# Will this change to a Trainium2 kernel pass its check?

The kernel runs 3 model parts in a row (whispe, codegen350, persimmon) on the 8 cores of one Trainium2 chip. It is written with Tile and Bass and kept as a source tree under src/, which a build step joins into one file. The check builds it, runs it in the instruction-level simulator with the race detector on, and compares the outputs with a reference. The source before the change passes.

## The change

~~~diff
--- a/src/codegen350/loads.py
+++ b/src/codegen350/loads.py
@@ -1,5 +1,5 @@
 from src.common.stream import by_chunk, chunked, gated
-BEHIND = {8: ["r_mix0"], 10: ["r_mix1"]}
+BEHIND = {8: ["r_mix0"], 11: ["r_h0"]}
 def loads(K):
     m, w = K.mem, lambda n: K.ins["codegen350_" + n]
     wu, wd = by_chunk(w("w_up")), w("w_down").rearrange("(k p) n -> p k n", p=128)
--- a/src/codegen350/order.py
+++ b/src/codegen350/order.py
@@ -13,13 +13,11 @@
     ffn.up(K, 0, 1)
     ffn.gelu(K, 0, 1)
     heads(K, 0)
-    fuse.chunk(K, 2)
     heads(K, 1)
-    for k in (3, 4):
-        fuse.upper(K, k)
     ffn.up(K, 1, 0)
     ffn.gelu(K, 1, 0)
-    for k in (5, 6):
+    K.pool.wait_ge(S.aug, 20)
+    for k in range(2, 8):
         fuse.upper(K, k)
     K.pe.wait_ge(S.rr, 4)
     K.pe.wait_ge(S.ev, 6)
@@ -31,7 +29,7 @@
     K.act.preload_act_table_set("exp_and_others")
     K.pe.wait_ge(S.ve, 2)
     scores.maxima_row(K, HEADS, 3, 1, on_dve=True)
-    for k in (3, 4, 5, 6):
+    for k in (2, 3, 4, 5):
         fuse.lower(K, k)
     ffn.hidden(K, 1, 0, 0)
     qkv.wait_heads(K)
@@ -46,7 +44,6 @@
     softmax.values(K, HEADS, 3, 1, 2)
     softmax.values(K, HEADS, 3, 1, 3)
     ffn.mixed(K, 1)
-    fuse.chunk(K, 7)
     ffn.hidden(K, 1, 1, 1)
     ffn.turn_mix(K, 1)
     scores.score_half(K, HEADS, 4, 0, 0, banks=(5, 6))
@@ -58,6 +55,8 @@
     scores.maxima_row(K, HEADS, 4, 0, on_dve=True)
     softmax.piece(K, HEADS, 4, 0, 0)
     softmax.piece(K, HEADS, 4, 0, 1)
+    for k in (6, 7):
+        fuse.lower(K, k)
     K.pool.wait_ge(S.r_p[3][1], exchange.HERE)
     before.deal(K, 2)
     softmax.values(K, HEADS, 4, 0, 0)
--- a/src/common/sems.py
+++ b/src/common/sems.py
@@ -9,7 +9,7 @@
     fo yq
     small col colv tab tp4 tq4
     rq sw t2 r1 rr vt vtt ve
-    sq fa fu bc br be bs bu
+    sq fa fb fu bc br be bs bu
     f3 y3
     sent sent_p0 sent_p1 sent_y got0 got0b got1 got20 got21 got22 got23 fin
 """.split()
--- a/src/persimmon/fuse.py
+++ b/src/persimmon/fuse.py
@@ -2,20 +2,26 @@
 from src.common.stream import landed
 from src.persimmon.config import load
 GAIN, BIAS, UP = 8, 16, 4
+ON_POOL = 4
 def upper(K, c):
     S, m = K.sem, K.mem
     j, u = divmod(c, 2)
-    K.act.wait_ge(*landed(K, load(f"wu{8 + c}")))
+    eng = K.act if c < ON_POOL else K.pool
+    eng.wait_ge(*landed(K, load(f"wu{8 + c}")))
     if c >= 4:
-        K.act.wait_ge(S.fu, c - 3)
-    K.act.activation(out=m.tmp3[:, c % 4, :], in_=m.wu3[:, 8 + c, :], func=ACT.Copy, scale=m.colb[:, u, GAIN + 4 + j : GAIN + 5 + j]).then_inc(S.fa, 1)
+        eng.wait_ge(S.fu, c - 3)
+    out, src, g1 = m.tmp3[:, c % 4, :], m.wu3[:, 8 + c, :], m.colb[:, u, GAIN + 4 + j : GAIN + 5 + j]
+    if c < ON_POOL:
+        K.act.activation(out=out, in_=src, func=ACT.Copy, scale=g1).then_inc(S.fa, 1)
+    else:
+        K.pool.tensor_scalar(out=out, in0=src, scalar1=g1, scalar2=None, op0=ALU.mult).then_inc(S.fb, 1)
 def lower(K, c):
     S, m = K.sem, K.mem
     j, u = divmod(c, 2)
     K.dve.wait_ge(*landed(K, load(f"wu{c}")))
     if c == 0:
         K.dve.wait_ge(S.zp, 3)
-    K.dve.wait_ge(S.fa, c + 1)
+    K.dve.wait_ge(*((S.fa, c + 1) if c < ON_POOL else (S.fb, c - ON_POOL + 1)))
     g0 = m.colb[:, u, GAIN + j : GAIN + j + 1]
     K.dve.scalar_tensor_tensor(out=m.w3[:, c, :], in0=m.wu3[:, c, :], scalar=g0, in1=m.tmp3[:, c % 4, :], op0=ALU.mult, op1=ALU.add).then_inc(S.fu, 1)
 def chunk(K, c):
--- a/src/persimmon/loads.py
+++ b/src/persimmon/loads.py
@@ -1,7 +1,7 @@
 from src.common.kit import row
 from src.common.stream import gated
 from src.persimmon.config import DOWN
-BEHIND = {1: ["r_mix2", "r_h0"], 7: ["r_h4"], 27: ["r_h5"]}
+BEHIND = {4: ["r_h4"], 24: ["r_h5"]}
 def loads(K):
     S, m, w = K.sem, K.mem, lambda n: K.ins["persimmon_" + n]
     wu = w("w_up").rearrange("(f j p u) n -> p (f j) u n", f=2, j=4, u=2)
--- a/src/persimmon/order.py
+++ b/src/persimmon/order.py
@@ -18,8 +18,6 @@
         if m == 7:
             before_out.add(K, 0)
             before_out.send(K, 0)
-    landed_rows(K, K.pool, (2,), K.sem.got0b)
-    landed_rows(K, K.pool, (3, 4), K.sem.got1)
     for n in range(4):
         for T in range(2):
             ffn.down_first(K, n, T)
@@ -29,6 +27,9 @@
             if n == 3 and T:
                 out.landed_on(K, K.dve, 0)
             ffn.down(K, n, T)
+        if n == 1:
+            landed_rows(K, K.pool, (2,), K.sem.got0b)
+            landed_rows(K, K.pool, (3, 4), K.sem.got1)
     for n in (2, 3):
         out.add(K, n)
         out.send(K, n)
--- a/src/schedule.py
+++ b/src/schedule.py
@@ -22,8 +22,8 @@
     vectors.small_loads(K)
     stream.stream(K, first.load("wo2"), whispe_weights[2:])
     stream.stream(K, first.load("xq0"), first_loads.own_tokens(K))
-    stream.stream(K, second.load("wq"), second_loads.loads(K))
-    stream.stream(K, third.load("wu0"), third_loads.loads(K))
+    stream.stream(K, second.load("wq"), second_loads.loads(K), depth=5)
+    stream.stream(K, third.load("wu0"), third_loads.loads(K), depth=5)
     K.sp.wait_ge(*quadnorm.arrived(K, 5))
     landed_rows(K, K.sp, (0, 1), K.sem.got0)
 def finish(K):
~~~

## Review

The diff moves fuse.upper and fuse.lower calls in src/codegen350/order.py and adds a Pool wait on S.aug of 20. What order do the calls stand in there, and what surrounds each moved call?

~~~text
$ cat -n src/codegen350/order.py | sed -n '1,80p'
1	from src.codegen350 import ffn, out, qkv
2	from src.codegen350.config import HEADS
3	from src.common import exchange, quadnorm, scores, softmax
4	from src.persimmon import fuse
5	from src.persimmon import norm as next_norm
6	from src.whispe import order as before
7	from src.whispe import out as before_out
8	def layer(K):
9	    S = K.sem
10	    ffn.up(K, 0, 0)
11	    ffn.gelu(K, 0, 0)
12	    quadnorm.turn(K, 4, 1)
13	    ffn.up(K, 0, 1)
14	    ffn.gelu(K, 0, 1)
15	    heads(K, 0)
16	    fuse.chunk(K, 2)
17	    heads(K, 1)
18	    for k in (3, 4):
19	        fuse.upper(K, k)
20	    ffn.up(K, 1, 0)
21	    ffn.gelu(K, 1, 0)
22	    for k in (5, 6):
23	        fuse.upper(K, k)
24	    K.pe.wait_ge(S.rr, 4)
25	    K.pe.wait_ge(S.ev, 6)
26	    K.pe.wait_ge(S.hs, 5)
27	    scores.score_half(K, HEADS, 3, 1, 0, banks=(5, 6))
28	    scores.score_half(K, HEADS, 3, 1, 1, after=12)
29	    ffn.up(K, 1, 1)
30	    ffn.gelu(K, 1, 1)
31	    K.act.preload_act_table_set("exp_and_others")
32	    K.pe.wait_ge(S.ve, 2)
33	    scores.maxima_row(K, HEADS, 3, 1, on_dve=True)
34	    for k in (3, 4, 5, 6):
35	        fuse.lower(K, k)
36	    ffn.hidden(K, 1, 0, 0)
37	    qkv.wait_heads(K)
38	    softmax.piece(K, HEADS, 3, 1, 0)
39	    softmax.piece(K, HEADS, 3, 1, 1)
40	    ffn.hidden(K, 1, 1, 0)
41	    softmax.values(K, HEADS, 3, 1, 0)
42	    softmax.piece(K, HEADS, 3, 1, 2)
43	    softmax.values(K, HEADS, 3, 1, 1)
44	    softmax.piece(K, HEADS, 3, 1, 3)
45	    ffn.hidden(K, 1, 0, 1)
46	    softmax.values(K, HEADS, 3, 1, 2)
47	    softmax.values(K, HEADS, 3, 1, 3)
48	    ffn.mixed(K, 1)
49	    fuse.chunk(K, 7)
50	    ffn.hidden(K, 1, 1, 1)
51	    ffn.turn_mix(K, 1)
52	    scores.score_half(K, HEADS, 4, 0, 0, banks=(5, 6))
53	    for n in range(2):
54	        for T in range(2):
55	            ffn.down(K, 1, n, T)
56	        ffn.deal(K, 1, n)
57	    scores.score_half(K, HEADS, 4, 0, 1, banks=(5, 6))
58	    scores.maxima_row(K, HEADS, 4, 0, on_dve=True)
59	    softmax.piece(K, HEADS, 4, 0, 0)
60	    softmax.piece(K, HEADS, 4, 0, 1)
61	    K.pool.wait_ge(S.r_p[3][1], exchange.HERE)
62	    before.deal(K, 2)
63	    softmax.values(K, HEADS, 4, 0, 0)
64	    softmax.values(K, HEADS, 4, 0, 1)
65	    ffn.mixed(K, 0)
66	    ffn.hidden(K, 0, 0, 0)
67	    ffn.hidden(K, 0, 0, 1)
68	    out.add(K, 1)
69	    next_norm.read(K)
70	    ffn.turn_mix(K, 0)
71	    ffn.hidden(K, 0, 1, 0)
72	    quadnorm.combine(K, 5)
73	    next_norm.finish(K)
74	    ffn.hidden(K, 0, 1, 1)
75	    ffn.down(K, 0, 0, 0)
76	    ffn.down(K, 0, 0, 1)
77	    quadnorm.turn(K, 5, 2)
78	    for T in range(2):
79	        ffn.down(K, 0, 1, T)
80	    fuse.bias_rows(K)
~~~

The layer order of lines 10-80 was shown: chunks 2 and 7 were fused whole at lines 16 and 49, chunks 3 to 6 split. From the new Pool wait in the diff: who increments S.aug, S.fa, S.fu and S.fb, who waits or clears them, and where do the tiles tmp3, wu3 and colb appear?

~~~text
$ grep -rnE '\baug\b|\bfa\b|\bfb\b|\bfu\b|tmp3|wu3|\bcolb\b|fuse\.' src
src/common/arena.py:17:A2, _ = lay(BASE, ("tmp3", [128, 4, 1024], BF), ("wide", [128, 2, 4, 128], BF))
src/common/arena.py:31:D, END_D = lay(END_C, ("wu3", [128, 16, 1024], BF))
src/common/arena.py:37:    ("veca", [9, 256], BF), ("vecb", [24, 256], BF), ("cola", [128, 4, 9], F32), ("colb", [128, 4, 24], F32),
src/common/vectors.py:41:    K.dve.tensor_copy(out=K.mem.colb[:], in_=src).then_inc(K.sem.colv, 1)
src/common/sems.py:4:    q qe aug
src/common/sems.py:12:    sq fa fu bc br be bs bu
src/whispe/order.py:40:    K.pe.wait_ge(K.sem.aug, 12)
src/whispe/order.py:119:            fuse.chunk(K, m // 2)
src/whispe/order.py:131:            fuse.columns(K)
src/whispe/ffn.py:17:            ffn.gelu(K, 4 * b + t, K.mem.colb[:, 2 + t % 2, t // 2 : t // 2 + 1], K.mem.hid[:, b % 2, t, :])
src/whispe/qkv.py:51:        K.pool.tensor_copy(out=apart[0:64, h, block(b)], in_=dst[heads(h), block(b)]).then_inc(S.aug, 1)
src/persimmon/fuse.py:10:        K.act.wait_ge(S.fu, c - 3)
src/persimmon/fuse.py:11:    K.act.activation(out=m.tmp3[:, c % 4, :], in_=m.wu3[:, 8 + c, :], func=ACT.Copy, scale=m.colb[:, u, GAIN + 4 + j : GAIN + 5 + j]).then_inc(S.fa, 1)
src/persimmon/fuse.py:18:    K.dve.wait_ge(S.fa, c + 1)
src/persimmon/fuse.py:19:    g0 = m.colb[:, u, GAIN + j : GAIN + j + 1]
src/persimmon/fuse.py:20:    K.dve.scalar_tensor_tensor(out=m.w3[:, c, :], in0=m.wu3[:, c, :], scalar=g0, in1=m.tmp3[:, c % 4, :], op0=ALU.mult, op1=ALU.add).then_inc(S.fu, 1)
src/persimmon/fuse.py:26:    src = m.colb[:, 0:2, BIAS : BIAS + 8].rearrange("p u r -> p r u").unsqueeze(3).broadcast_to([128, 8, 2, 32])
src/persimmon/fuse.py:40:                    m.bank(n)[32 * g : 32 * g + 32], lhsT=m.bcol[:, c, :], rhs=m.wu3[:, c, 512 * n : 512 * n + 512], start=s == 0, stop=s == 3
src/persimmon/fuse.py:53:    up = m.colb[:, 2:4, UP : UP + 4].rearrange("p v r -> p r v")
src/persimmon/norm.py:8:    K.pool.wait_ge(K.sem.aug, 20)
src/persimmon/order.py:7:    fuse.bias_sum(K)
src/persimmon/ffn.py:11:        K.pe.wait_ge(K.sem.fu, CHUNKS)
src/persimmon/loads.py:9:    gates = {0: [(S.fu, 8)], 1: [(S.fu, 8)], 2: [(S.q, 9), (S.tab, 1)], 3: [(S.q, 9)], 4: [(S.q, 9)], 5: [(S.q, 9)]}
src/persimmon/loads.py:11:        *[(m.wu3[:, c], wu[:, c // 2, c % 2]) for low in range(8) for c in (low, low + 8)],
src/codegen350/config.py:7:LOADS = "wq wk wv wo wu0 wu1 wu2 wu3 wd0 wd1 wd2 wd3".split()
src/codegen350/tables.py:6:    K.pool.wait_ge(S.aug, AUG0)
src/codegen350/order.py:16:    fuse.chunk(K, 2)
src/codegen350/order.py:19:        fuse.upper(K, k)
src/codegen350/order.py:23:        fuse.upper(K, k)
src/codegen350/order.py:35:        fuse.lower(K, k)
src/codegen350/order.py:49:    fuse.chunk(K, 7)
src/codegen350/order.py:80:    fuse.bias_rows(K)
src/codegen350/ffn.py:18:        ffn.gelu(K, NUMBER[b, pair] + e, K.mem.colb[:, 2 + e, 2 + pair : 3 + pair], K.mem.hid[:, b, m, :])
src/codegen350/qkv.py:41:        K.pool.wait_ge(S.aug, AUG0 + 4)
src/codegen350/qkv.py:58:            K.pool.tensor_copy(out=dst[0:64, h, block(b)], in_=src[heads(h), block(b)]).then_inc(S.aug, 1)
src/codegen350/qkv.py:69:    K.pe.wait_ge(K.sem.aug, AUG0 + 8)
~~~

From the calls of heads at lines 15 and 17 and of qkv at line 37: what does the rest of src/codegen350/order.py hold, beginning with line 80?

~~~text
$ cat -n src/codegen350/order.py | sed -n '80,130p'
80	    fuse.bias_rows(K)
81	    K.pool.wait_ge(*quadnorm.arrived(K, 5))
82	    for n in range(2):
83	        ffn.deal(K, 0, n)
84	    before_out.send(K, 0)
85	    before_out.send(K, 1)
86	    out.send(K, 1)
87	def heads(K, b):
88	    for x in qkv.ORDER:
89	        qkv.project(K, b, x)
90	        qkv.take(K, b, x)
91	    qkv.rotate(K, b, 0)
92	    qkv.turn_values(K, b)
93	    qkv.rotate(K, b, 1)
94	    qkv.split(K, b)
~~~

The grep listed every use: S.aug is raised in src/whispe/qkv.py line 51 and src/codegen350/qkv.py line 58, and src/persimmon/norm.py line 8 waits for 20. From that list: how many raises do split calls give?

~~~text
$ cat -n src/codegen350/qkv.py | sed -n '1,76p'
1	from src.codegen350.config import AUG0, CHUNKS, Q0, load
2	from src.common import quadnorm
3	from src.common.kit import ALU, BF, block, heads
4	from src.common.stream import landed
5	Q, KEYS, V = range(3)
6	T0 = 3
7	BANK = (2, 3, 4)
8	ORDER = (V, Q, KEYS)
9	def projected(b, x):
10	    return Q0 + 3 * b + ORDER.index(x) + 1
11	def project(K, b, x):
12	    S, m = K.sem, K.mem
13	    before = {(0, V): (S.ea, 6), (0, Q): (S.ea, 5), (0, KEYS): (S.ev, 5), (1, V): (S.ve, 1), (1, Q): (S.r1, 1), (1, KEYS): (S.r1, 2)}
14	    K.pe.wait_ge(*before[b, x])
15	    if x == ORDER[0]:
16	        K.pe.wait_ge(*quadnorm.arrived(K, 3 + b))
17	    w = (m.wq2, m.wk2, m.wv2)[x]
18	    K.pe.wait_ge(*landed(K, load(("wq", "wk", "wv")[x])))
19	    for c in range(CHUNKS):
20	        ins = K.pe.matmul(m.bank(BANK[x])[:, 0:256], lhsT=w[:, c, :], rhs=quadnorm.gathered(K, b, c), start=c == 0, stop=c == CHUNKS - 1)
21	    ins.then_inc(S.q, 1)
22	def take(K, b, x):
23	    S, m = K.sem, K.mem
24	    K.act.wait_ge(S.q, projected(b, x))
25	    src = m.bank(BANK[x])[:, 0:256]
26	    if x == V:
27	        if b:
28	            K.act.wait_ge(S.vtt, 1)
29	        K.act.copy(out=m.turn_v[:], in_=src).then_inc(S.vt, 1)
30	        return
31	    if b:
32	        K.act.wait_ge(S.sw, x + 1)
33	        K.act.wait_ge(S.t2, T0 + x + 1)
34	    K.act.copy(out=m.turn_q[:, x, :], in_=src).then_inc(S.rq, 1)
35	def rotate(K, b, x):
36	    S, m, n = K.sem, K.mem, 2 * b + x
37	    if n == 0:
38	        K.pool.wait_ge(S.colv, 3)
39	        K.dve.wait_ge(S.colv, 3)
40	    if n == 2:
41	        K.pool.wait_ge(S.aug, AUG0 + 4)
42	    swapped = m.bank(BANK[x])[:, 256:512]
43	    K.pe.wait_ge(S.rq, n + 1)
44	    K.pe.matmul(swapped, lhsT=m.swap[:], rhs=m.turn_q[:, x, :], start=True, stop=True).then_inc(S.sw, 1)
45	    K.pool.wait_ge(S.rq, n + 1)
46	    K.pool.tensor_tensor(out=m.turn_2[:, x, :], in0=m.turn_q[:, x, :], in1=m.cos[:, block(b)], op=ALU.mult).then_inc(S.t2, 1)
47	    K.dve.wait_ge(S.sw, n + 1)
48	    K.dve.tensor_tensor(out=m.turn_1[:, x, :], in0=swapped, in1=m.sin[:, block(b)], op=ALU.mult).then_inc(S.r1, 1)
49	    K.dve.wait_ge(S.r1, n + 1)
50	    K.dve.wait_ge(S.t2, T0 + n + 1)
51	    K.dve.tensor_tensor(out=(m.qn, m.kn)[x][:, block(b)], in0=m.turn_1[:, x, :], in1=m.turn_2[:, x, :], op=ALU.add).then_inc(S.rr, 1)
52	def split(K, b):
53	    S, m = K.sem, K.mem
54	    K.pool.wait_ge(S.t2, T0 + 2 * b + 2)
55	    for x, (src, dst) in enumerate(((m.qn, m.qa), (m.kn, m.ka))):
56	        K.pool.wait_ge(S.rr, 2 * b + x + 1)
57	        for h in range(2):
58	            K.pool.tensor_copy(out=dst[0:64, h, block(b)], in_=src[heads(h), block(b)]).then_inc(S.aug, 1)
59	def turn_values(K, b):
60	    S, m = K.sem, K.mem
61	    out = m.bank(BANK[V]).bitcast(BF)[:, 512:768]
62	    K.pe.wait_ge(S.vt, b + 1)
63	    for T in range(2):
64	        ins = K.pe.transpose(out[:, 128 * T : 128 * T + 128], m.turn_v[:, 128 * T : 128 * T + 128], m.ident[:])
65	    ins.then_inc(S.vtt, 1)
66	    K.act.wait_ge(S.vtt, b + 1)
67	    K.act.copy(out=m.v[:, 2 * b : 2 * b + 2, :, 0:64], in_=out.rearrange("p (T h c) -> p T h c", T=2, h=2)).then_inc(S.ve, 1)
68	def wait_heads(K):
69	    K.pe.wait_ge(K.sem.aug, AUG0 + 8)
~~~

From the grep hits at src/common/arena.py lines 17 and 31: which tiles lie on the same bytes as tmp3 and wu3, at which base, and with what sizes?

~~~text
$ cat -n src/common/arena.py | sed -n '1,75p'
1	from math import prod
2	from concourse import mybir
3	from src.common.kit import BF, F32
4	BASE, TOP = 16512, 229344
5	def lay(at, *rows):
6	    plan = {}
7	    for name, shape, dtype in rows:
8	        plan[name] = (shape, dtype, at)
9	        at += (prod(shape[1:]) * (4 if dtype == F32 else 2) + 31) // 32 * 32
10	    return plan, at
11	A, END_A = lay(
12	    BASE,
13	    ("x", [128, 6, 1024], BF), ("h1", [128, 8, 768], BF),
14	    ("wq1", [128, 8, 128], BF), ("wk1", [128, 8, 128], BF), ("wv1", [128, 8, 128], BF),
15	    ("bv1", [1, 128], BF), ("bo1", [1, 1024], BF),
16	)
17	A2, _ = lay(BASE, ("tmp3", [128, 4, 1024], BF), ("wide", [128, 2, 4, 128], BF))
18	A3, END_A3 = lay(BASE, ("wd3", [128, 8, 2048], BF))
19	B, END_B = lay(END_A, ("wo1", [128, 8, 1024], BF), ("wu1", [128, 8, 512], BF), ("wd1", [128, 4, 1024], BF))
20	B2, END_B2 = lay(
21	    END_A,
22	    ("w3", [128, 8, 1024], BF),
23	    ("turn_q", [128, 2, 256], BF), ("turn_1", [128, 2, 256], F32), ("turn_2", [128, 2, 256], F32), ("turn_v", [128, 256], BF),
24	    ("relu3", [128, 4, 256], F32), ("bd3", [1, 2048], BF), ("brow", [128, 1024], BF),
25	)
26	C, END_C = lay(
27	    END_B,
28	    ("wq2", [128, 8, 128], BF), ("wk2", [128, 8, 128], BF), ("wv2", [128, 8, 128], BF),
29	    ("wo2", [128, 1024], BF), ("wu2", [128, 8, 512], BF), ("wd2", [128, 4, 1024], BF),
30	)
31	D, END_D = lay(END_C, ("wu3", [128, 16, 1024], BF))
32	E, END_E = lay(
33	    END_D,
34	    ("ident", [128, 128], BF), ("ones", [128, 128], BF), ("sel", [128, 2, 32], BF),
35	    ("quad", [128, 4, 32], F32), ("mask_qk", [128, 128], BF), ("mask_kq", [128, 128], BF),
36	    ("swap", [128, 128], BF), ("s16", [128, 16], F32), ("s32", [128, 32], F32), ("half", [128, 1], F32),
37	    ("veca", [9, 256], BF), ("vecb", [24, 256], BF), ("cola", [128, 4, 9], F32), ("colb", [128, 4, 24], F32),
38	    ("bd12", [33, 1024], BF),
39	    ("vecq", [128, 256], BF), ("spread", [128, 128], BF), ("tableq", [128, 4, 256], BF),
40	    ("cos", [128, 512], BF), ("sin", [128, 512], BF), ("rcos", [128, 4, 16], BF), ("rsin", [128, 4, 16], BF),
41	    ("stat1", [128, 6, 2, 6], F32), ("mv1", [128, 6, 2], F32), ("rstd1", [128, 6], F32),
42	    ("qn", [128, 768], BF), ("kn", [128, 768], BF), ("qa", [128, 2, 768], BF), ("ka", [128, 2, 768], BF), ("v", [128, 6, 2, 65], BF),
43	    ("mcol", [128, 2, 4], BF), ("mpart", [128, 2, 2], BF), ("pT", [128, 4, 2, 256], BF), ("rsum", [128, 4], F32),
44	    ("mix", [128, 5, 2, 128], BF), ("mixT", [128, 2, 256], BF), ("mixg", [32, 3, 8, 128], BF), ("mixgT", [128, 2, 8, 32], BF), ("xq", [128, 3, 256], BF), ("z", [128, 3, 256], F32),
45	    ("stat", [128, 6, 6], F32), ("mv", [128, 6, 2], F32), ("var", [128, 6], F32), ("rstd", [128, 6], F32),
46	    ("cent", [128, 2, 256], F32), ("hq", [128, 2, 256], BF), ("hT", [128, 6, 256], BF),
47	    ("every", [128, 3, 8, 256], BF), ("hid", [128, 2, 4, 256], BF), ("part", [128, 2, 2, 1024], BF), ("pe", [128, 3, 2, 1024], BF),
48	    ("y", [128, 5, 256], BF), ("y3", [128, 4, 128], BF),
49	)
50	E1, _ = lay(E["mixg"][2], ("bcol", [128, 16, 32], BF), ("bup3", [128, 8], F32))
51	PRELUDE = ("s16", "s32")
52	assert A3["wd3"][2] + 6 * 4096 <= A["wq1"][2]
53	assert END_A3 <= END_A and END_B2 <= END_B and END_E <= TOP, (END_A3 - END_A, END_B2 - END_B, END_E - TOP)
54	class Arena:
55	    def __init__(self, nc, stack):
56	        stack.enter_context(nc.sbuf_tensor("arena", [128, TOP - BASE], mybir.dt.uint8))
57	        self.psum = stack.enter_context(nc.psum_tensor("banks", [128, 8 * 512], F32))
58	        self.placed = []
59	        for plan in (A, A2, A3, B, B2, C, D, E, E1):
60	            for name, (shape, dtype, at) in plan.items():
61	                t = nc.alloc_sbuf_tensor_at(name, shape, dtype, offset=at)
62	                setattr(self, name, t)
63	                if name not in PRELUDE:
64	                    self.placed.append(t)
65	    def bank(self, i, n=1):
66	        return self.psum[:, 512 * i : 512 * (i + n)]
~~~

The lines gave four S.aug raises per split, eight for both after AUG0, on Pool; tmp3 lies at BASE, under x and the start of wd3. Hazards open: tmp3 reuse, the colb read by Pool, fa/fb counts, Pool blocking on S.fu, landing counts, and the SP queue. From BEHIND in the diff: which loads now stand behind r_h4 and r_h5?

~~~text
$ cat -n src/persimmon/loads.py | sed -n '1,40p'
1	from src.common.kit import row
2	from src.common.stream import gated
3	from src.persimmon.config import DOWN
4	BEHIND = {1: ["r_mix2", "r_h0"], 7: ["r_h4"], 27: ["r_h5"]}
5	def loads(K):
6	    S, m, w = K.sem, K.mem, lambda n: K.ins["persimmon_" + n]
7	    wu = w("w_up").rearrange("(f j p u) n -> p (f j) u n", f=2, j=4, u=2)
8	    wd = w("w_down").rearrange("(k p) n -> p k n", p=128)
9	    gates = {0: [(S.fu, 8)], 1: [(S.fu, 8)], 2: [(S.q, 9), (S.tab, 1)], 3: [(S.q, 9)], 4: [(S.q, 9)], 5: [(S.q, 9)]}
10	    out = [
11	        *[(m.wu3[:, c], wu[:, c // 2, c % 2]) for low in range(8) for c in (low, low + 8)],
12	        *[
13	            (m.wd3[:, k, cols], wd[:, k, cols], *gates.get(k, [(S.zp, 3)]))
14	            for k in DOWN for cols in (slice(0, 1024), slice(1024, 2048))
15	        ],
16	        (m.bd3[:], row(w("b_down")), (S.dn, 12)),
17	    ]
18	    return gated(K, out, BEHIND)
~~~

The earlier lines showed imports of chunked, gated and landed from src/common/stream.py. From the depth=5 arguments in the diff: what does depth bound, how does BEHIND become a wait, and how are landing counts formed?

~~~text
$ cat -n src/common/stream.py | sed -n '1,75p'
1	from src.common.exchange import HERE
2	from src.common.sems import RING
3	def stream(K, first, loads, depth=RING):
4	    ring = K.sem.ring
5	    for k, (dst, src, *gates) in enumerate(loads, first):
6	        for gate in gates:
7	            K.sp.wait_ge(*gate)
8	        if k >= RING:
9	            K.sp.wait_ge(ring[k % RING], 16 * (k // RING))
10	        if k >= depth and depth < RING:
11	            K.sp.wait_ge(ring[(k - depth) % RING], 16 * ((k - depth) // RING + 1))
12	        K.sp.dma_start(out=dst, in_=src).then_inc(ring[k % RING], 16)
13	def gated(K, loads, behind):
14	    for at, arrivals in behind.items():
15	        loads[at] = (*loads[at], *((getattr(K.sem, name), HERE) for name in arrivals))
16	    return loads
17	def landed(K, k):
18	    return K.sem.ring[k % RING], 16 * (k // RING + 1)
19	def by_chunk(ap):
20	    return ap.rearrange("(j p u) n -> p j u n", j=4, u=2)
21	def chunked(t):
22	    return t.rearrange("p (j u) n -> p j u n", u=2)
~~~

The earlier lines did not show AUG0, the LOADS of persimmon, or the waits that name r_h0, r_h4, r_h5, r_mix0. From the diff's BEHIND and from AUG0 in src/codegen350/qkv.py line 1: where are they set, and where do Pool and SP wait?

~~~text
$ grep -rnE 'AUG0 =|LOADS|def load|DOWN =|AHEAD|r_h|r_mix|BEHIND|got0b|got1\b|K\.sp\.wait|depth|K\.pool\.wait_ge' src
src/schedule.py:27:    K.sp.wait_ge(*quadnorm.arrived(K, 5))
src/schedule.py:31:    K.pool.wait_ge(S.sent, 15 * SENT)
src/schedule.py:32:    K.pool.wait_ge(S.sent_y, 9 * 8)
src/schedule.py:33:    K.pool.wait_ge(S.sent_p0, 6 * SENT)
src/schedule.py:34:    K.pool.wait_ge(S.sent_p1, 4 * SENT)
src/schedule.py:43:    done = {(S.got0, 1): [K.y0[:, :]], (S.got0b, 1): [K.y0b[:, :]], (S.got1, 1): [K.y1[:, :]], **{(S.got2[n], 1): [K.y2[n][:, :]] for n in range(4)}, (S.fin, 2): [*(t[:] for t in m.placed), m.psum[:]]}
src/common/stream.py:3:def stream(K, first, loads, depth=RING):
src/common/stream.py:7:            K.sp.wait_ge(*gate)
src/common/stream.py:9:            K.sp.wait_ge(ring[k % RING], 16 * (k // RING))
src/common/stream.py:10:        if k >= depth and depth < RING:
src/common/stream.py:11:            K.sp.wait_ge(ring[(k - depth) % RING], 16 * ((k - depth) // RING + 1))
src/common/fold.py:22:    K.pool.wait_ge(K.sem.yq, PLACE[f] + 1)
src/common/quadnorm.py:21:    K.pool.wait_ge(S.vr, q + 1)
src/common/quadnorm.py:43:    K.pool.wait_ge(S.hs, q + 1)
src/common/quadnorm.py:44:    gather(K, m.every[:, slot], m.hT[:, q, :], S.r_h[q])
src/common/quadnorm.py:50:    return K.sem.r_h[q], HERE
src/common/ffn.py:38:    K.pool.wait_ge(S.ea, e + 1)
src/common/ffn.py:39:    K.pool.wait_ge(S.ev, e + 1)
src/common/exchange.py:8:    K.pool.wait_ge(K.sem.hello, HERE)
src/common/sems.py:14:    sent sent_p0 sent_p1 sent_y got0 got0b got1 got20 got21 got22 got23 fin
src/common/sems.py:18:    r_mix0 r_mix1 r_mix2
src/common/sems.py:19:    r_h0 r_h1 r_h2 r_h3 r_h4 r_h5
src/common/sems.py:34:        self.r_mix = [getattr(self, f"r_mix{b}") for b in range(3)]
src/common/sems.py:35:        self.r_h = [getattr(self, f"r_h{q}") for q in range(6)]
src/whispe/config.py:5:LOADS = "x0 x1 x2 x3 wq x4 x5 wk wv wo0 wo1 wo2 wo3 wu0 wu1 wd0 wd1 xq0 xq1 xq2 xq3".split()
src/whispe/config.py:6:def load(name):
src/whispe/config.py:7:    return LOADS.index(name)
src/whispe/norm_in.py:13:    K.pool.wait_ge(S.st, i + 1)
src/whispe/loads.py:9:def loads(K):
src/whispe/qkv.py:48:        K.pool.wait_ge(S.pw1, 6)
src/whispe/qkv.py:49:    K.pool.wait_ge(S.qe, 3 * b + x + 1)
src/whispe/oproj.py:10:    K.pool.wait_ge(S.mix, b + 1)
src/whispe/oproj.py:11:    deal_tokens(K, m.mixg[:, b], m.mix[:, b], S.r_mix[b])
src/whispe/oproj.py:21:    K.pe.wait_ge(S.r_mix[b], HERE)
src/persimmon/norm.py:8:    K.pool.wait_ge(K.sem.aug, 20)
src/persimmon/config.py:1:from src.codegen350.config import LOADS as SECOND
src/persimmon/config.py:2:from src.whispe.config import LOADS as FIRST
src/persimmon/config.py:5:DOWN = (2, 3, 4, 5, 6, 7, 0, 1)
src/persimmon/config.py:8:LOADS = [*(f"wu{c + 8 * f}" for c in range(8) for f in range(2)), *(f"wd{k}{n}" for k in DOWN for n in range(2)), "bd"]
src/persimmon/config.py:9:def load(name):
(70 lines in all)
~~~

Load k waits for load k-depth on its own ring slot, and BEHIND adds waits on arrivals; AUG0 was not printed, nor were persimmon's early orders. Open: Pool stands on S.fu 3 and 4 inside the new loop. From Pool waits at src/common/ffn.py lines 38-39: does gelu use Pool or need a Pool result before lower 3?

~~~text
$ cat -n src/common/ffn.py | sed -n '1,65p'
1	from src.common.exchange import deal_rows
2	from src.common.kit import ACT, halves_first
3	def slot_of(K, t):
4	    return K.mem.bank(t % 4 // 2)[:, 256 * (t % 2) : 256 * (t % 2) + 256]
5	def bank_of(K, d):
6	    return K.mem.bank(d - 14 if d in (14, 15) else 2 + d % 4)
7	def up(K, t, m, weight, chunks, rhs):
8	    S = K.sem
9	    if t >= 4 and t % 2 == 0:
10	        K.pe.wait_ge(S.ge, t - 2)
11	    for c in range(chunks):
12	        ins = K.pe.matmul(slot_of(K, t), lhsT=weight[:, c, 128 * m : 128 * m + 128], rhs=rhs(c), start=c == 0, stop=c == chunks - 1)
13	    ins.then_inc(S.up, 1)
14	def gelu(K, t, bias, hid):
15	    K.act.wait_ge(K.sem.up, t + 2 - t % 2)
16	    K.act.activation(out=halves_first(hid), in_=slot_of(K, t), func=ACT.Gelu_apprx_tanh, bias=bias).then_inc(K.sem.ge, 1)
17	def down(K, i, n, T, terms, start=True, stop=True):
18	    S, d = K.sem, 4 * i + 2 * n + T
19	    e = d // 2
20	    if e >= 2 and start:
21	        K.pe.wait_ge((S.ea, S.ev)[T], e - 1)
22	    for k, (l, r) in enumerate(terms):
23	        ins = K.pe.matmul(
24	            bank_of(K, d), lhsT=l[:, 128 * T : 128 * T + 128], rhs=r[:, 512 * n : 512 * n + 512],
25	            start=start and k == 0, stop=stop and k == len(terms) - 1,
26	        )
27	    if stop:
28	        ins.then_inc(S.dn, 1)
29	def keep(K, i, n, T, dst, sent=()):
30	    S, d = K.sem, 4 * i + 2 * n + T
31	    eng = (K.act, K.dve)[T]
32	    for gate in sent:
33	        eng.wait_ge(*gate)
34	    eng.wait_ge(S.dn, d + 1)
35	    (K.act.copy if T == 0 else K.dve.tensor_copy)(out=dst, in_=bank_of(K, d)).then_inc((S.ea, S.ev)[T], 1)
36	def deal(K, i, n, dst, src, arrival, sent):
37	    S, e = K.sem, 2 * i + n
38	    K.pool.wait_ge(S.ea, e + 1)
39	    K.pool.wait_ge(S.ev, e + 1)
40	    deal_rows(K, dst, src, arrival, sent)
~~~

The loads file showed wd3 chunks 0 and 1 gated by S.fu 8, and the r_h4 gate now at the fifth load. From score_half and maxima_row at src/codegen350/order.py lines 27-33, which precede the lower calls: do they wait for anything that Pool does after the new upper loop?

~~~text
$ cat -n src/common/scores.py | sed -n '1,80p'
1	from src.common.kit import ALU, AX, BF, block, heads
2	def score_half(K, A, r, b, T, banks=None, after=None):
3	    S, m, banks = K.sem, K.mem, banks or A.score_banks
4	    q0 = 256 * b + 128 * T
5	    top = q0 + 128 if A.causal else A.keys
6	    out = [m.bank(banks[h], 2 if A.keys > 512 else 1) for h in range(2)]
7	    K.pe.wait_ge(S.mx, 4 * r + 2 * T if after is None else after)
8	    spans = [(k, min(top, k + 512)) for k in range(0, top, 512)]
9	    for k0, k1 in spans:
10	        for h in range(2):
11	            last = not A.causal and k1 == top
12	            ins = K.pe.matmul(out[h][:, k0:k1], lhsT=m.qn[heads(h), q0 : q0 + 128], rhs=m.kn[heads(h), k0:k1], start=True, stop=not A.causal or k1 < top)
13	            if last:
14	                ins.then_inc(S.sc, 1)
15	    if A.causal:
16	        for h in range(2):
17	            K.pe.matmul(out[h][:, q0:top], lhsT=m.ident[:], rhs=m.mask_qk[:], start=False, stop=True).then_inc(S.sc, 1)
18	    K.dve.wait_ge(S.sc, 4 * r + 2 * T - 2)
19	    width = 1024 if A.keys > 512 else 512
20	    step = (banks[1] - banks[0]) * 512 // width
21	    first = banks[0] * 512 // width
22	    both = m.psum[:].rearrange("q (x k) -> q x k", k=width)[:, first : first + step + 1 : step, 0:top]
23	    K.dve.tensor_reduce(out=m.mcol[:, r % 2, T::2], in_=both, axis=AX.X, op=ALU.max, negate=True).then_inc(S.mx, 2)
24	def score_unit(K, A, r, b, T, h, gate=None):
25	    S, m, u = K.sem, K.mem, 4 * r + 2 * T + h
26	    q0, out = 256 * b + 128 * T, m.bank(A.score_banks[h], 2)
27	    K.pe.wait_ge(*(gate or (S.mx, u - 1)))
28	    for k0, k1 in ((0, 512), (512, A.keys)):
29	        ins = K.pe.matmul(out[:, k0:k1], lhsT=m.qa[:, h, q0 : q0 + 128], rhs=m.ka[:, h, k0:k1], start=True, stop=True)
30	    ins.then_inc(S.sc, 1)
31	    K.dve.wait_ge(S.sc, u - 3)
32	    i = 2 * h + T
33	    K.dve.tensor_reduce(out=m.mcol[:, r % 2, i : i + 1], in_=out[:, 0 : A.keys], axis=AX.X, op=ALU.max, negate=True).then_inc(S.mx, 1)
34	def maxima_row(K, A, r, b, bank=None, on_dve=False):
35	    S, m, n = K.sem, K.mem, A.piece0[r]
36	    out = m.bank(4 + n % 2 if bank is None else bank).bitcast(BF)[64:65, 0:512]
37	    K.pe.wait_ge(S.mx, 4 * r + 4)
38	    if n >= 2 and bank is None:
39	        K.pe.wait_ge(S.ex, n - 1)
40	    for i in range(4):
41	        ins = K.pe.transpose(out[:, 128 * i : 128 * i + 128], m.mcol[:, r % 2, i : i + 1], m.ident[:])
42	    ins.then_inc(S.mr, 1)
43	    eng = K.dve if on_dve else K.act
44	    eng.wait_ge(S.mr, r + 1)
45	    (K.dve.tensor_copy if on_dve else K.act.copy)(out=m.qa[64:65, :, block(b)], in_=out.rearrange("o (h q) -> o h q", h=2)).then_inc(S.mq, 1)
~~~

score_half, maxima_row and gelu use PE, DVE and Act and wait for no later Pool work, so Pool standing on S.fu 3 and 4 closes no cycle there. From fuse.bias_rows and fuse.chunk in the grep: by which waits does PE read wu3 at lines 22-60, and did any of them rest on Act having done the upper halves?

~~~text
$ cat -n src/persimmon/fuse.py | sed -n '18,70p'
18	    K.dve.wait_ge(S.fa, c + 1)
19	    g0 = m.colb[:, u, GAIN + j : GAIN + j + 1]
20	    K.dve.scalar_tensor_tensor(out=m.w3[:, c, :], in0=m.wu3[:, c, :], scalar=g0, in1=m.tmp3[:, c % 4, :], op0=ALU.mult, op1=ALU.add).then_inc(S.fu, 1)
21	def chunk(K, c):
22	    upper(K, c)
23	    lower(K, c)
24	def columns(K):
25	    m = K.mem
26	    src = m.colb[:, 0:2, BIAS : BIAS + 8].rearrange("p u r -> p r u").unsqueeze(3).broadcast_to([128, 8, 2, 32])
27	    K.dve.tensor_copy(out=m.bcol[:].rearrange("p (r u) x -> p r u x", u=2), in_=src).then_inc(K.sem.bc, 1)
28	def bias_rows(K):
29	    S, m = K.sem, K.mem
30	    K.pe.wait_ge(S.bc, 1)
31	    K.pe.wait_ge(S.ea, 8)
32	    K.pe.wait_ge(S.ev, 8)
33	    for n in range(2):
34	        for s in range(4):
35	            for g in range(4):
36	                c = 4 * s + g
37	                if n == 0:
38	                    K.pe.wait_ge(*landed(K, load(f"wu{c}")))
39	                ins = K.pe.matmul(
40	                    m.bank(n)[32 * g : 32 * g + 32], lhsT=m.bcol[:, c, :], rhs=m.wu3[:, c, 512 * n : 512 * n + 512], start=s == 0, stop=s == 3
41	                )
42	        ins.then_inc(S.br, 1)
43	    for n in range(2):
44	        K.act.wait_ge(S.br, n + 1)
45	        K.act.copy(out=m.brow[:, 512 * n : 512 * n + 512], in_=m.bank(n)).then_inc(S.be, 1)
46	def bias_sum(K):
47	    S, m, out = K.sem, K.mem, K.mem.bank(7)[:, 0:8]
48	    K.pe.wait_ge(S.be, 2)
49	    for t in range(8):
50	        ins = K.pe.matmul(out[:, t : t + 1], lhsT=m.brow[:, 128 * t : 128 * t + 128], rhs=m.ones[:, 0:1], start=True, stop=True)
51	    ins.then_inc(S.bs, 1)
52	    K.dve.wait_ge(S.bs, 1)
53	    up = m.colb[:, 2:4, UP : UP + 4].rearrange("p v r -> p r v")
54	    K.dve.scalar_tensor_tensor(
55	        out=m.bup3[:].rearrange("p (r v) -> p r v", v=2), in0=out.rearrange("p (r v) -> p r v", v=2), scalar=1.0 / 32, in1=up, op0=ALU.mult, op1=ALU.add
56	    ).then_inc(S.bu, 1)
~~~

The scores and gelu lines left the moved landed_rows calls open. From the hunk of src/persimmon/order.py in the diff: what stands before and after the new place of landed_rows?

~~~text
$ cat -n src/persimmon/order.py | sed -n '1,50p'
1	from src.codegen350 import out as before_out
2	from src.common import consts
3	from src.common.outputs import landed_rows
4	from src.persimmon import ffn, fuse, out
5	from src.whispe import out as first_out
6	def layer(K):
7	    fuse.bias_sum(K)
8	    K.pe.wait_ge(K.sem.hs, 6)
9	    consts.warm(K, 20, 6)
10	    for m in range(8):
11	        ffn.up(K, m)
12	        if m % 2:
13	            ffn.relu(K, m - 1)
14	            ffn.relu(K, m)
15	        if m == 2:
16	            first_out.add(K, 2)
17	            first_out.send(K, 2)
18	        if m == 7:
19	            before_out.add(K, 0)
20	            before_out.send(K, 0)
21	    landed_rows(K, K.pool, (2,), K.sem.got0b)
22	    landed_rows(K, K.pool, (3, 4), K.sem.got1)
23	    for n in range(4):
24	        for T in range(2):
25	            ffn.down_first(K, n, T)
26	            if n >= 2 and T:
27	                out.add(K, n - 2)
28	                out.send(K, n - 2)
29	            if n == 3 and T:
30	                out.landed_on(K, K.dve, 0)
31	            ffn.down(K, n, T)
32	    for n in (2, 3):
33	        out.add(K, n)
34	        out.send(K, n)
~~~

In printed lines landed_rows is moved behind the second down pass on Pool, and bias_rows waits for each wu load itself and for S.bc, S.ea and S.ev, but names none of S.fa, S.fb and S.fu. Not opened: AUG0, the size of RING, landed_rows, the range of semaphores, and the ordering of mixg with bcol. Does the changed kernel pass the check?

## Verdict

1. The change gives the upper products of chunks 4-7 to Pool with counter fb, moves upper and lower calls, shifts load gates, sets depth 5 and delays landed_rows.
2. tmp3: upper 4-7 reuse slots 0-3. Act waited for fu c-3; Pool now does. Lower c-4 itself waited for fa, so Act's write and DVE's read precede Pool's write.
3. Counts: chunks 0-3 raise fa to 4, chunks 4-7 raise fb to 4, each in order on one engine; lower waits for the matching count. fu still reaches 8 in DVE order before wd0 and wd1 overwrite tmp3 (arena lines 17-18, persimmon loads line 9).
4. Pool blocking weighs most: upper 7 stands on fu 4. Before lower 3, DVE does score reductions and maxima_row, which wait for PE; gelu uses Act. None waits for Pool work behind the loop. Lower 6 and 7 come after upper 6 and 7. No cycle in the lines read.
5. S.aug: split issues four raises per block on Pool before the wait; 20 fits AUG0+8 if AUG0 is 12, likely from whispe's PE wait.
6. Loads: wu3 lies alone in D. The r_h4 gate now stands before wu2, and turn 4 precedes the loop. Depth waits name only earlier loads. The r_h0 gate moves from persimmon's second load to codegen350's last, so it now stands before all persimmon loads.
7. landed_rows, the semaphore range and mixg under bcol were not opened; they stay open, likely harmless.

Forecast: passes.

## The check

~~~text
tile_stack_whispe_codegen350_persimmon.py: 40 modules, 1515 lines
Relative error of output 0 in the simulator: 3.332e-03
Relative error of output 1 in the simulator: 4.742e-03
Relative error of output 2 in the simulator: 5.692e-03
1 passed
~~~

## What the pass rests on

The changed kernel passed, with relative errors of 3.332e-03, 4.742e-03 and 5.692e-03. The open points raised no failure. What does the check report when Pool no longer waits for S.fu before it writes a reused slot of tmp3?

For chunks 6 and 7, the wait on S.fu, c - 3, in fuse.upper is what keeps Pool from writing slot c % 4 of tmp3 before DVE has read chunk c - 4 from it. Chunks 2 and 3 are scaled by Act and read by lower 2 and 3, which stand on DVE behind the score reductions. Without the wait, upper 6 and 7 on Pool wait for S.aug and their own wu3 loads, neither of which follows those accesses in the lines read. Pool's write should then conflict with Act's write or DVE's read in slots 2 and 3.

~~~diff
--- a/src/persimmon/fuse.py
+++ b/src/persimmon/fuse.py
@@ -9,7 +9,7 @@
     eng = K.act if c < ON_POOL else K.pool
     eng.wait_ge(*landed(K, load(f"wu{8 + c}")))
     if c >= 4:
-        eng.wait_ge(S.fu, c - 3)
+        pass
     out, src, g1 = m.tmp3[:, c % 4, :], m.wu3[:, 8 + c, :], m.colb[:, u, GAIN + 4 + j : GAIN + 5 + j]
     if c < ON_POOL:
         K.act.activation(out=out, in_=src, func=ACT.Copy, scale=g1).then_inc(S.fa, 1)
~~~

Data race: the race detector likely reports a RaceCondition on tmp3 between Pool's tensor_scalar for chunk 6 or 7 and Act's activation or DVE's scalar_tensor_tensor for chunk 2 or 3.

~~~text
tile_stack_whispe_codegen350_persimmon.py: 40 modules, 1515 lines
E   concourse.bass_interp.WorkerRaceCondition: Worker process crashed during simulation: 1 (exit code 1), 2 (exit code 1), 3 (exit code 1), 4 (exit code 1), 5 (exit code 1), 6 (exit code 1), 7 (exit code 1), 8 (exit code 1)
E   Worker 1 raised bass_rust.RaceCondition: Single-core race (core 0)
E   WRITE(timed_kernel/tmp3_101) without proper synchronization with prior op WRITE(timed_kernel/tmp3_101) which is Activation instruction #97, but this WRITE is only synchronized with Activation instructions through #93.
E   Prior Instruction I-1981 : ACT Activation wait:S[ring6]>=80 out=[dt.bfloat16@timed_kernel/tmp3_101_set+2048:[[4096, 128], [1, 1024]]] in=[dt.bfloat16@timed_kernel/wu3_121_set+10240:[[16384, 128], [1, 1024]], 0, dt.float32@timed_kernel/colb_135_set+13:[[96, 128], [1, 1]], 0] func=ActivationFunctionType.Copy  update:S[fa]++1 layer=timed_kernel
E   Current Instruction I-1989 :  PL TensorScalarPtr wait:S[ring6]>=96 out=[dt.bfloat16@timed_kernel/tmp3_101_set+2048:[[4096, 128], [1, 1024]]] in=[dt.bfloat16@timed_kernel/wu3_121_set+14336:[[16384, 128], [1, 1024]], dt.float32@timed_kernel/colb_135_set+15:[[96, 128], [1, 1]]] op0=AluOpType.mult reverse0=False op1=AluOpType.bypass reverse1=False apply_transpose=False is_tensor_scalar_addr=False is_scalar_tensor_tensor=False is_tensor_tensor_scan=False negate_second_output=False  update:S[fb]++1 layer=timed_kernel
E   Prior WRITE AP: PhysicalAccessPattern(ap=[[4096, 128], [1, 1024]], offset=2048, dtype=dt.bfloat16, dynamic_ap_info=None, memref='timed_kernel/tmp3_101', memsetref='timed_kernel/tmp3_101_set', shape_register=None, bass_ap=None)
E   Current WRITE AP: PhysicalAccessPattern(ap=[[4096, 128], [1, 1024]], offset=2048, dtype=dt.bfloat16, dynamic_ap_info=None, memref='timed_kernel/tmp3_101', memsetref='timed_kernel/tmp3_101_set', shape_register=None, bass_ap=None)
E   Shadow view of prior WRITE:16
E   Shadow view of current WRITE:16
E   Prior Instruction Traceback:
E     File "test_sim_stack_whispe_codegen350_persimmon.py", line 1161, in test_tile_stack_whispe_codegen350_persimmon
E       _rtest()
E     File "test_sim_stack_whispe_codegen350_persimmon.py", line 867, in test_tile_stack_whispe_codegen350_persimmon
E       _ret = tile_stack_whispe_codegen350_persimmon_kernel(tc, ins, outs)
E     File "src/main.py:24, in tile_stack_whispe_codegen350_persimmon_kernel
E       schedule__layers(K)
E     File "src/schedule.py:49, in schedule__layers
E       codegen350_order__layer(K)
E     File "src/codegen350/order.py:21, in codegen350_order__layer
E       persimmon_fuse__upper(K, k)
E     File "src/persimmon/fuse.py:15, in persimmon_fuse__upper
E       K.act.activation(out=out, in_=src, func=common_kit__ACT.Copy, scale=g1).then_inc(S.fa, 1)
E   Current Instruction Traceback:
E     File "test_sim_stack_whispe_codegen350_persimmon.py", line 1161, in test_tile_stack_whispe_codegen350_persimmon
E       _rtest()
E     File "test_sim_stack_whispe_codegen350_persimmon.py", line 867, in test_tile_stack_whispe_codegen350_persimmon
E       _ret = tile_stack_whispe_codegen350_persimmon_kernel(tc, ins, outs)
E     File "src/main.py:24, in tile_stack_whispe_codegen350_persimmon_kernel
E       schedule__layers(K)
E     File "src/schedule.py:49, in schedule__layers
E       codegen350_order__layer(K)
E     File "src/codegen350/order.py:21, in codegen350_order__layer
E       persimmon_fuse__upper(K, k)
E     File "src/persimmon/fuse.py:17, in persimmon_fuse__upper
E       K.pool.tensor_scalar(out=out, in0=src, scalar1=g1, scalar2=None, op0=common_kit__ALU.mult).then_inc(S.fb, 1)
E   caused by RuntimeError: in instruction I-1989: OpDebugInfo(OpDebugInfoData { op_name: None, tensorizer_id: None, filename: Some("tile_stack_whispe_codegen350_persimmon.py"), lineno: Some(726), bass_funcname: Some("persimmon_fuse__upper"), kernel_name: Some("test_tile_stack_whispe_codegen350_persimmon:timed_kernel"), 
E   (The other workers' errors are in this exception's `raised`, and on stderr.)
1 failed
~~~

## Why

In src/persimmon/fuse.py, chunks c and c - 4 share slot c % 4 of tmp3. The change moves the upper products of chunks 4 to 7 from Act to Pool and keeps the wait for S.fu at c - 3. DVE's lower for chunk c - 4 brings that count, after waiting for Act's S.fa and reading the slot. The changed kernel passed. With the wait removed, a RaceCondition named Pool's write for chunk 6 and Act's write for chunk 2, both at offset 2048 of tmp3. The runs do not isolate the S.aug wait, the load gates, depth=5 or the moved landed_rows calls. To carry away: before the change and in the version that passed, a tmp3 slot was rewritten after a wait for its previous reader's S.fu count; without that wait, Pool's rewrite raced.

Read before the verdict: src/codegen350/order.py:1-80, src/codegen350/order.py:80-130, src/codegen350/qkv.py:1-76, src/common/arena.py:1-75, src/persimmon/loads.py:1-40, src/common/stream.py:1-75, src/common/ffn.py:1-65, src/common/scores.py:1-80, src/persimmon/fuse.py:18-70, src/persimmon/order.py:1-50.
